# Will this change to a Trainium2 kernel pass its check?

The kernel runs 3 model parts in a row (pe, gru, lumina) on the 8 cores of one Trainium2 chip. It is written with Tile and Bass and kept as a source tree under src/, which a build step joins into one file. The check builds it, runs it in the instruction-level simulator with the race detector on, and compares the outputs with a reference. The source before the change passes.

## The change

~~~diff
--- a/src/pe/attention.py
+++ b/src/pe/attention.py
@@ -1,6 +1,5 @@
 from concourse import mybir
 from src.common import attend
-from src.common.warm import warm
 from src.pe import config as c
 AF = mybir.ActivationFunctionType
 BLOCKS = (512, 768, 1024, 0, 256)
@@ -18,10 +17,8 @@
     b, i, (at, w) = p // 6, p % 6 // 3, CHUNKS[p % 3]
     u = use(p)
     s.mx.wait(nc.tensor, u - 1)
-    if p == 0:
-        s.ht.wait(nc.tensor, 10)
-        s.qb.wait(nc.tensor, 6)
-        s.vv.wait(nc.tensor, 5)
+    s.ht.wait(nc.tensor, 10)
+    s.qb.wait(nc.tensor, 5)
     s.ro.wait(nc.tensor, 12 if b else 10)
     q = slice(128 * tile(b, i), 128 * tile(b, i) + 128)
     for h, x in enumerate(AB):
@@ -58,6 +55,8 @@
     s.ex.wait(nc.tensor, n - 1)
     if n == 0:
         s.t1.wait(nc.tensor, 6)
+        s.qb.wait(nc.tensor, 6)
+        s.vv.wait(nc.tensor, 5)
         s.fr.wait(nc.tensor, 6)
     q = slice(BLOCKS[b], BLOCKS[b] + Q)
     for kt in range(2):
@@ -103,10 +102,7 @@
         s.nd.up(attend.weigh(nc, out, cut(ps), cut(rc)))
 def programs(nc, a, t, k, s):
     n_blocks = len(BLOCKS)
-    pairs = iter(range(6 * n_blocks))
-    for _ in range(6):
-        score_pair(nc, a, t, s, next(pairs))
-        warm(nc, a, t, 3)
+    pairs = iter(range(6, 6 * n_blocks))
     turn_maxima(nc, a, t, k, s, 0)
     scores(nc, a, t, s, 0)
     for n in range(PER * n_blocks):
@@ -126,7 +122,9 @@
         if n % PER == PER - 1:
             invert(nc, a, t, s, n // PER)
     for b in range(n_blocks):
-        for p in range(6 * b, 6 * b + 6):
+        if b == 0:
+            negate(nc, t, s, 0)
+        for p in range(6 * b, 6 * b + 6) if b else ():
             max_pair(nc, a, t, s, p)
             if p % 6 == 3:
                 negate(nc, t, s, 2 * b)
--- a/src/pe/front.py
+++ b/src/pe/front.py
@@ -3,10 +3,11 @@
 from src.lumina import load as l_load
 from src.pe import attention, ln_a, load, proj, qkv
 from src.pe import config as c
-PE = """H12 T0 H3 T1 H2 B K0 T2 Q0 T3 V0 c0 c1 T4 c2 V1 c3 T5 c4 c5 K1 k0 T6 Q1 q0 T7 V2 k1 T8 q1 V3 T9 K2 Q2
-        k2 V4 q2"""
-ACT = "W T0 T1 B K0 D0 T2 Q0 D1 T3 V0 c0 c1 T4 c2 V1 c3 T5 c4 c5 K1 T6 Q1 T7 V2 T8 V3 T9 K2 Q2 V4"
-DVE = "S0 G0 S1 N0 G1 A W S2 N1 G2 S3 N2 G3 S4 N3 G4 S5 N4 G5 S6 N5 G6 S7 N6 G7 S8 N7 G8 S9 N8 G9 k0 q0 N9 k1 q1 k2 q2"
+PE = """H12 T0 H3 T1 H2 B K0 T2 Q0 T3 V0 c0 c1 T4 c2 c3 T5 c4 c5 K1 k0 T6 Q1 q0 T7 V1 k1 T8 q1 T9 K2 k2
+        P0 V2 P1 V3 P2 Q2 P3 V4 q2 P4 H2 P5 H2"""
+ACT = "W T0 T1 B K0 D0 T2 Q0 D1 T3 V0 c0 c1 T4 c2 c3 T5 c4 c5 K1 T6 Q1 T7 V1 T8 T9 K2 V2 V3 Q2 V4"
+DVE = """S0 G0 S1 N0 G1 A W S2 N1 G2 S3 N2 G3 S4 N3 G4 S5 N4 G5 S6 N5 G6 S7 N6 G7 S8 N7 G8 S9 N8 G9 k0 q0 N9 k1 q1 k2
+         M0 M1 M2 M3 q2 M4 M5"""
 UNIT = {"K": lambda g: 2 * g, "Q": lambda g: 2 * g + 1}
 def steps(order):
     for step in order.split():
@@ -32,6 +33,8 @@
                 warm(nc, a, t, i, 6)
             elif op == "c":
                 qkv.table_block(nc, a, t, k, s, i)
+            elif op == "P":
+                attention.score_pair(nc, a, t, s, i)
             elif op == "V":
                 qkv.values(nc, a, t, s, i)
             elif op in "KQ":
@@ -60,6 +63,8 @@
                 ln_a.aggregate(nc, t, s, i)
             elif op == "N":
                 ln_a.normalize(nc, t, s, i)
+            elif op == "M":
+                attention.max_pair(nc, a, t, s, i)
             elif op == "A":
                 ln_a.gain(nc, t, s, stream, tk)
             elif op == "W":
~~~

## Review

The diff moves score_pair and max_pair of block 0 from src/pe/attention.py into the PE and DVE order strings of src/pe/front.py. What do the unchanged lines of attention.py set for score_pair, max_pair, turn_maxima and their semaphores?

~~~text
$ cat -n src/pe/attention.py | sed -n '1,80p'
1	from concourse import mybir
2	from src.common import attend
3	from src.common.warm import warm
4	from src.pe import config as c
5	AF = mybir.ActivationFunctionType
6	BLOCKS = (512, 768, 1024, 0, 256)
7	Q, PER = 256, 5
8	CHUNKS = ((0, 512), (512, 512), (1024, 256))
9	SPREAD = ((1, 0), (1, 0), (1, 1), (1, 1), (0, 0))
10	AB = ("A", "B")
11	def head(h):
12	    return slice(64 * h, 64 * h + 64)
13	def tile(b, i):
14	    return BLOCKS[b] // 128 + i
15	def use(p):
16	    return 2 * p + p // 6
17	def score_pair(nc, a, t, s, p):
18	    b, i, (at, w) = p // 6, p % 6 // 3, CHUNKS[p % 3]
19	    u = use(p)
20	    s.mx.wait(nc.tensor, u - 1)
21	    if p == 0:
22	        s.ht.wait(nc.tensor, 10)
23	        s.qb.wait(nc.tensor, 6)
24	        s.vv.wait(nc.tensor, 5)
25	    s.ro.wait(nc.tensor, 12 if b else 10)
26	    q = slice(128 * tile(b, i), 128 * tile(b, i) + 128)
27	    for h, x in enumerate(AB):
28	        last = nc.tensor.matmul(a.bank((u + h) % 3, w), lhsT=t["Q" + x][head(h), q], rhs=t["K" + x][head(h), at : at + w], start=True, stop=True)
29	    s.s.up(last)
30	def max_pair(nc, a, t, s, p):
31	    s.s.wait(nc.vector, p + 1)
32	    i = p // 3
33	    for h in range(2):
34	        s.mx.up(attend.maxima(nc, a.bank((use(p) + h) % 3, CHUNKS[p % 3][1]), t["mx"][:, i % 2, h, p % 3 : p % 3 + 1]))
35	def negate(nc, t, s, i):
36	    s.mx.wait(nc.vector, use(3 * i + 2) + 2)
37	    s.nm.up(attend.negate(nc, t["mx"][:, i % 2, :, :], t["nmx"][:, tile(i // 2, i % 2), :]))
38	def turn_maxima(nc, a, t, k, s, b):
39	    u = use(6 * b + 5) + 2
40	    s.mx.wait(nc.tensor, u - 2)
41	    s.nm.wait(nc.tensor, 2 * b + 2)
42	    for i in range(2):
43	        for h in range(2):
44	            row = slice(64 - 64 * h, 65 - 64 * h)
45	            last = nc.tensor.transpose(a.bank_bf(u % 3, 128, rows=row, at=128 * i), t["nmx"][:, tile(b, i), h : h + 1], k.ident)
46	    s.nt.up(last)
47	def store_maxima(nc, a, t, s, b):
48	    u = use(6 * b + 5) + 2
49	    s.nt.wait(nc.vector, b + 1)
50	    s.fr.wait(nc.vector, 6)
51	    for h, x in enumerate(AB):
52	        row = slice(64 - 64 * h, 65 - 64 * h)
53	        last = nc.vector.tensor_copy(t["Q" + x][row, BLOCKS[b] : BLOCKS[b] + Q], a.bank_bf(u % 3, 256, rows=row))
54	    s.mx.up(last)
55	def scores(nc, a, t, s, n):
56	    b, pair = n // PER, 4 + 2 * (n % 2)
57	    s.mx.wait(nc.tensor, use(6 * b + 5) + 3)
58	    s.ex.wait(nc.tensor, n - 1)
59	    if n == 0:
60	        s.t1.wait(nc.tensor, 6)
61	        s.fr.wait(nc.tensor, 6)
62	    q = slice(BLOCKS[b], BLOCKS[b] + Q)
63	    for kt in range(2):
64	        j = 2 * (n % PER) + kt
65	        for h, x in enumerate(AB):
66	            last = nc.tensor.matmul(a.bank(pair + h, Q, at=Q * kt), lhsT=t["K" + x][:, 128 * j : 128 * j + 128], rhs=t["Q" + x][:, q], start=True, stop=True)
67	    s.st2.up(last)
68	def exponentials(nc, a, t, s, n):
69	    s.st2.wait(nc.scalar, n + 1)
70	    s.po.wait(nc.scalar, n - 2)
71	    s.ex.up(nc.scalar.activation(t["PT"][:, n % 3, :], a.bank(4 + 2 * (n % 2), 1024), AF.Exp, scale=c.SCALE))
72	def weigh(nc, a, t, s, n):
73	    b = n // PER
74	    s.ex.wait(nc.tensor, n + 1)
75	    if n % PER == 0:
76	        s.nd.wait(nc.tensor, 2 * b)
77	    for kt in range(2):
78	        j = 2 * (n % PER) + kt
79	        for h in range(2):
80	            last = nc.tensor.matmul(a.bank(3, Q, at=Q * h), lhsT=t["V"][:, j, 64 * h : 64 * h + 128], rhs=t["PT"][:, n % 3, 512 * h + Q * kt : 512 * h + Q * kt + Q],
~~~

score_pair writes banks 0 to 2 through (u+h) mod 3 after mx of u-1 and reads QA, QB, KA, KB; max_pair reads those banks after s of p+1; scores uses banks 4 to 7. What do the loops of front.py place ahead of and behind the new P and M steps on each engine?

~~~text
$ cat -n src/pe/front.py | sed -n '1,80p'
1	from src.common.sems import sems
2	from src.common.warm import warm
3	from src.lumina import load as l_load
4	from src.pe import attention, ln_a, load, proj, qkv
5	from src.pe import config as c
6	PE = """H12 T0 H3 T1 H2 B K0 T2 Q0 T3 V0 c0 c1 T4 c2 V1 c3 T5 c4 c5 K1 k0 T6 Q1 q0 T7 V2 k1 T8 q1 V3 T9 K2 Q2
7	        k2 V4 q2"""
8	ACT = "W T0 T1 B K0 D0 T2 Q0 D1 T3 V0 c0 c1 T4 c2 V1 c3 T5 c4 c5 K1 T6 Q1 T7 V2 T8 V3 T9 K2 Q2 V4"
9	DVE = "S0 G0 S1 N0 G1 A W S2 N1 G2 S3 N2 G3 S4 N3 G4 S5 N4 G5 S6 N5 G6 S7 N6 G7 S8 N7 G8 S9 N8 G9 k0 q0 N9 k1 q1 k2 q2"
10	UNIT = {"K": lambda g: 2 * g, "Q": lambda g: 2 * g + 1}
11	def steps(order):
12	    for step in order.split():
13	        yield step[0], int(step[1:] or 0)
14	def section(tc, a, t, k, ins, stream):
15	    nc = tc.nc
16	    s = sems(tc, "pf", "vt vec bm be ws st ag ve rs hr tr ht cd ct cs pj qb rt t1 qc ro fr pv vv s mx nm nt st2 ex po ln rc nd pp wo fin")
17	    done = {}
18	    a.used.clear()
19	    with tc.tile_critical(name="pe_front", done=done):
20	        tk = load.first(nc, t, ins, stream)
21	        nc.scalar.preload_act_table_set("natural_log_exp_and_others")
22	        tk |= load.second(nc, t, ins, stream, tk)
23	        for i in range(c.TILES):
24	            ln_a.rstd(nc, t, k, s, i)
25	        qkv.frame(nc, t, s)
26	        for op, i in steps(PE):
27	            if op == "T":
28	                ln_a.transpose(nc, a, t, k, s, i)
29	            elif op == "B":
30	                ln_a.biases(nc, a, t, s, stream, tk)
31	            elif op == "H":
32	                warm(nc, a, t, i, 6)
33	            elif op == "c":
34	                qkv.table_block(nc, a, t, k, s, i)
35	            elif op == "V":
36	                qkv.values(nc, a, t, s, i)
37	            elif op in "KQ":
38	                qkv.project(nc, a, t, s, UNIT[op](i))
39	            else:
40	                qkv.rotate(nc, a, t, k, s, UNIT[op.upper()](i))
41	        for op, i in steps(ACT):
42	            if op == "D":
43	                qkv.duplicate(nc, t, s, stream, tk, i)
44	            elif op == "W":
45	                ln_a.scale_weights(nc, t, s, stream, tk, nc.scalar, range(3))
46	            elif op == "T":
47	                ln_a.evacuate(nc, a, t, s, i)
48	            elif op == "B":
49	                ln_a.store_biases(nc, a, t, s, stream, tk)
50	            elif op == "c":
51	                qkv.store_block(nc, a, t, s, i)
52	            elif op == "V":
53	                qkv.store_values(nc, a, t, s, i)
54	            else:
55	                qkv.add_bias(nc, a, t, s, UNIT[op](i))
56	        for op, i in steps(DVE):
57	            if op == "S":
58	                ln_a.stats(nc, t, s, stream, tk, i)
59	            elif op == "G":
60	                ln_a.aggregate(nc, t, s, i)
61	            elif op == "N":
62	                ln_a.normalize(nc, t, s, i)
63	            elif op == "A":
64	                ln_a.gain(nc, t, s, stream, tk)
65	            elif op == "W":
66	                ln_a.scale_weights(nc, t, s, stream, tk, nc.vector, range(3, 8))
67	            else:
68	                qkv.combine(nc, a, t, s, UNIT[op.upper()](i))
69	        attention.programs(nc, a, t, k, s)
70	        s.vv.wait(nc.sync, 5)
71	        s.ro.wait(nc.sync, 12)
72	        tk["w_down"] = load.down(nc, t, ins, stream, 1)
73	        tk |= l_load.modulation(nc, t, ins, stream)
74	        proj.fold_scale(nc, t, s, stream, tk)
75	        for eng in (nc.vector, nc.scalar, nc.tensor, nc.gpsimd):
76	            s.fin.up(eng.drain(fusable=True))
77	        done[(s.fin.sem, 4)] = a.touched()
78	    return tk
~~~

The diff also moves V1 to V3 and Q2 in the PE order, V1 to V3 in the ACT order, and q2 behind M3 in the DVE order. Which banks, semaphores and waits does qkv.py use for values, table_block and its rotary steps?

~~~text
$ cat -n src/pe/qkv.py | sed -n '1,80p'
1	from concourse import mybir
2	from src.common import rope
3	from src.pe import config as c
4	AF = mybir.ActivationFunctionType
5	ALU = mybir.AluOpType
6	def unit(m):
7	    at, n = c.GROUPS[m // 2]
8	    return (0 if m % 2 else 1), at, n, ("QA", "QB") if m % 2 else ("KA", "KB")
9	def frame(nc, t, s):
10	    s.rs.wait(nc.gpsimd, c.TILES)
11	    jobs = [(name, slice(half, half + 64), 0.0) for name, half in (("QA", 64), ("QB", 0), ("KA", 64), ("KB", 0))]
12	    for name, rows, value in jobs + [("KA", slice(64, 65), 1.0), ("KB", slice(0, 1), 1.0)]:
13	        s.fr.wait(nc.gpsimd, s.fr.n)
14	        s.fr.up(nc.gpsimd.memset(t[name][rows, :], value))
15	def duplicate(nc, t, s, stream, tk, j):
16	    for ticket in tk["cs"][3 * j : 3 * j + 3]:
17	        stream.need(nc.scalar, ticket)
18	    for h in range(2):
19	        s.cd.up(rope.duplicate(nc, t["csrow"], t["csdup"], c.TILES, j, h))
20	def block(x):
21	    return x // 3, *((0, 4, 0), (512, 4, 4), (1024, 2, 8))[x % 3]
22	def table_block(nc, a, t, k, s, x):
23	    j, at, w, tile = block(x)
24	    s.cd.wait(nc.tensor, 2 * j + 2)
25	    s.cs.wait(nc.tensor, x - 1)
26	    for n in range(w):
27	        last = rope.transpose(nc, t["csdup"], j, tile + n, w, n, k.ident, a.bank(4 + x % 2, 128 * w))
28	    s.ct.up(last)
29	def store_block(nc, a, t, s, x):
30	    j, at, w, _ = block(x)
31	    s.ct.wait(nc.scalar, x + 1)
32	    s.cs.up(nc.scalar.copy(t[("cosT", "sinT")[j]][:, at : at + 128 * w], a.bank(4 + x % 2, 128 * w)))
33	def project(nc, a, t, s, m):
34	    col, at, n, _ = unit(m)
35	    s.ws.wait(nc.tensor, 8)
36	    s.ht.wait(nc.tensor, (at + n) // 128)
37	    s.qb.wait(nc.tensor, m - 1)
38	    ps = a.bank(2 + m % 2, n)
39	    for ch in range(c.K):
40	        last = nc.tensor.matmul(ps, lhsT=t["wqkv"][:, col, ch, :], rhs=t["hT"][:, ch, at : at + n], start=ch == 0, stop=ch == c.K - 1)
41	    s.pj.up(last)
42	def add_bias(nc, a, t, s, m):
43	    col, at, n, _ = unit(m)
44	    s.be.wait(nc.scalar, 2)
45	    s.pj.wait(nc.scalar, m + 1)
46	    s.qb.up(nc.scalar.activation(t["qk0"][:, col, at : at + n], a.bank(2 + m % 2, n), AF.Identity, bias=t["beff"][:, col : col + 1]))
47	def rotate(nc, a, t, k, s, m):
48	    col, at, n, _ = unit(m)
49	    s.qb.wait(nc.tensor, m + 1)
50	    s.cs.wait(nc.tensor, 6)
51	    s.t1.wait(nc.tensor, m - 1)
52	    s.rt.up(nc.tensor.matmul(a.bank(4 + m % 2, n), lhsT=k.rot, rhs=t["qk0"][:, col, at : at + n], start=True, stop=True))
53	def combine(nc, a, t, s, m):
54	    col, at, n, names = unit(m)
55	    cols = slice(at, at + n)
56	    q, tmp = t["qk0"][:, col, cols], t["rope_tmp"][:, m % 2, 0:n]
57	    s.cs.wait(nc.vector, 6)
58	    s.rt.wait(nc.vector, m + 1)
59	    s.t1.up(nc.vector.tensor_tensor(out=tmp, in0=a.bank(4 + m % 2, n), in1=t["sinT"][:, cols], op=ALU.mult))
60	    s.qc.up(nc.vector.tensor_tensor(out=q, in0=q, in1=t["cosT"][:, cols], op=ALU.mult))
61	    s.qc.wait(nc.vector, m + 1)
62	    for h, name in enumerate(names):
63	        rows = slice(64 * h, 64 * h + 64)
64	        s.ro.up(nc.vector.tensor_tensor(out=t[name][rows, cols], in0=q[rows], in1=tmp[rows], op=ALU.add))
65	def values(nc, a, t, s, v):
66	    s.ws.wait(nc.tensor, 8)
67	    s.ht.wait(nc.tensor, 2 * v + 2)
68	    s.be.wait(nc.tensor, 3)
69	    s.vv.wait(nc.tensor, v - 1)
70	    for i in range(2):
71	        ps = a.bank(6 + v % 2, 128, at=128 * i)
72	        for ch in range(c.K):
73	            nc.tensor.matmul(ps, lhsT=t["hT"][:, ch, 128 * (2 * v + i) : 128 * (2 * v + i) + 128], rhs=t["wqkv"][:, 2, ch, :], start=ch == 0, stop=False)
74	        last = nc.tensor.matmul(ps, lhsT=t["ones"][0:1, :], rhs=t["bvrow"][:, :], start=False, stop=True)
75	    s.pv.up(last)
76	def store_values(nc, a, t, s, v):
77	    s.pv.wait(nc.scalar, v + 1)
78	    out = t["V"][:, 2 * v : 2 * v + 2, :].rearrange("p n (x d) -> p n x d", x=3)[:, :, 0::2, :]
79	    s.vv.up(nc.scalar.copy(out, a.bank(6 + v % 2, 256).rearrange("p (n x d) -> p n x d", n=2, x=2)))
~~~

qkv.py lines 66 to 79 put V4 in bank 6 (6 plus 4 mod 2), read by scalar in store_values; the H2 steps after P4 and P5 may overwrite a bank still being read. Which bank does warm write, and does it wait?

~~~text
$ grep -rnE . src/common/warm.py
1:def warm(nc, a, t, n, bank=7, times=4):
2:    ones = t["ones"][:, :].unsqueeze(1).broadcast_to([128, times, 128])
3:    for _ in range(n):
4:        last = nc.tensor.matmul(a.bank(bank, 128 * times).rearrange("p (n c) -> p n c", n=times), lhsT=t["ones"][:, :], rhs=ones, start=True, stop=True)
5:    return last
~~~

The counts in ht, qb, mx and ro decide P steps: how does the semaphore helper count an up and skip a wait?

~~~text
$ grep -rnE . src/common/sems.py
1:class Sem:
2:    def __init__(self, tc, name):
3:        self.sem = tc.alloc_semaphore(name)
4:        self.n = 0
5:        self.seen = {}
6:    def up(self, inst, by=1):
7:        inst.then_inc(self.sem, by)
8:        self.n += by
9:        return self.n
10:    def wait(self, engine, value):
11:        key = str(engine.engine)
12:        if value > self.seen.get(key, 0):
13:            engine.wait_ge(self.sem, value)
14:            self.seen[key] = value
15:def sems(tc, prefix, names):
16:    space = type("Sems", (), {})()
17:    for name in names.split():
18:        setattr(space, name, Sem(tc, f"{prefix}_{name}"))
19:    return space
~~~

The T and B steps in the PE order may use banks 0 to 2 as well, which the P steps then write. Which banks do transpose and biases of ln_a.py use, and who reads them under which semaphore?

~~~text
$ cat -n src/pe/ln_a.py | sed -n '1,80p'
1	from concourse import mybir
2	from src.common import norm
3	from src.pe import config as c
4	AF = mybir.ActivationFunctionType
5	ALU = mybir.AluOpType
6	def gain(nc, t, s, stream, tk):
7	    stream.need(nc.vector, tk["gb"][0])
8	    s.vec.up(nc.vector.tensor_copy(t["gain"][:, :], t["gb_a"][:, 0, :]))
9	def biases(nc, a, t, s, stream, tk):
10	    pe = nc.tensor
11	    for ticket in [tk["gb"][1]] + tk["w"] + [tk["bv"]]:
12	        stream.need(pe, ticket)
13	    b_a = t["gb_a"][:, 1, :]
14	    for m in range(2):
15	        for ch in range(c.K):
16	            pe.matmul(a.bank(7, 1, at=m), lhsT=t["wraw"][:, m, ch, :], rhs=b_a[:, ch : ch + 1], start=ch == 0, stop=ch == c.K - 1)
17	    row = a.bank(7, 128, rows=slice(0, 1), at=64)
18	    for ch in range(c.K):
19	        pe.matmul(row, lhsT=b_a[:, ch : ch + 1], rhs=t["wraw"][:, 2, ch, :], start=ch == 0, stop=False)
20	    s.bm.up(pe.matmul(row, lhsT=t["ones"][0:1, 0:1], rhs=t["bvraw"][:, :], start=False, stop=True))
21	def store_biases(nc, a, t, s, stream, tk):
22	    for ticket in tk["bqk"]:
23	        stream.need(nc.scalar, ticket)
24	    s.bm.wait(nc.scalar, 1)
25	    for m in range(2):
26	        s.be.up(nc.scalar.activation(t["beff"][:, m : m + 1], a.bank(7, 1, at=m), AF.Identity, bias=t["bqk"][:, m : m + 1]))
27	    s.be.up(nc.scalar.copy(t["bvrow"][:, :], a.bank(7, 128, rows=slice(0, 1), at=64)))
28	def scale_weights(nc, t, s, stream, tk, eng, chunks):
29	    s.vec.wait(eng, 1)
30	    for ticket in tk["w"]:
31	        stream.need(eng, ticket)
32	    for ch in chunks:
33	        out, w, g = t["wqkv"][:, :, ch, :], t["wraw"][:, :, ch, :], t["gain"][:, ch : ch + 1]
34	        if eng is nc.scalar:
35	            s.ws.up(eng.activation(out, w, AF.Copy, scale=g))
36	        else:
37	            s.ws.up(eng.tensor_scalar(out, w, g, None, ALU.mult))
38	def stats(nc, t, s, stream, tk, i):
39	    stream.need(nc.vector, tk["x", i])
40	    raw = t["raw"][:, i % 2, :]
41	    for j in range(2):
42	        s.st.up(nc.vector.bn_stats(out=raw[:, 6 * j : 6 * j + 6], in_=t["x"][:, i, 512 * j : 512 * j + 512]))
43	def aggregate(nc, t, s, i):
44	    s.st.wait(nc.vector, 2 * i + 2)
45	    s.ag.up(nc.vector.bn_aggr(out=t["mv"][:, i, :], in_=t["raw"][:, i % 2, :]))
46	def rstd(nc, t, k, s, i):
47	    s.ag.wait(nc.gpsimd, i + 1)
48	    s.rs.up(norm.rstd(nc, t["mv"][:, i, 1:2], t["rs"][:, i : i + 1], k.mhalf[:, 0:1], c.EPS, s.ve))
49	def normalize(nc, t, s, i):
50	    s.rs.wait(nc.vector, i + 1)
51	    s.tr.wait(nc.vector, i - 2)
52	    s.hr.up(norm.normalize(nc, t[f"hrow{i % 3}"][:, :], t["x"][:, i, :], t["mv"][:, i, 0:1], t["rs"][:, i : i + 1]))
53	def transpose(nc, a, t, k, s, i):
54	    s.hr.wait(nc.tensor, i + 1)
55	    s.ht.wait(nc.tensor, i - 1)
56	    ps, h = a.bank_bf(i % 2), t[f"hrow{i % 3}"]
57	    for ch in range(c.K):
58	        last = nc.tensor.transpose(ps[:, 128 * ch : 128 * ch + 128], h[:, ch :: c.K], k.ident)
59	    s.tr.up(last)
60	def evacuate(nc, a, t, s, i):
61	    s.tr.wait(nc.scalar, i + 1)
62	    ps = a.bank_bf(i % 2).rearrange("p (c r) -> p c r", c=c.K)
63	    s.ht.up(nc.scalar.copy(t["hT"][:, :, 128 * i : 128 * i + 128], ps))
~~~

warm.py line 4 writes 512 columns of the given bank with no wait, and front.py line 32 passes bank 6. sems.py skips a wait for a value no higher than one the same engine has already waited for; transpose uses banks 0 and 1. Where are tiles mx and nmx placed?

~~~text
$ grep -rnE '"n?mx"|\bmx\b|rope_tmp|qk0|\bhT\b' src
src/pe/front.py:16:    s = sems(tc, "pf", "vt vec bm be ws st ag ve rs hr tr ht cd ct cs pj qb rt t1 qc ro fr pv vv s mx nm nt st2 ex po ln rc nd pp wo fin")
src/pe/plan.py:4:    "hT": ("A", 20480, (128, 8, 1280), BF),
src/pe/plan.py:10:    "qk0": ("A", 57344, (128, 2, 1280), BF),
src/pe/plan.py:24:    "mx": ("D", 3776, (128, 2, 2, 3), F32),
src/pe/plan.py:35:    "rope_tmp": ("D", 32768, (128, 2, 512), BF),
src/pe/plan.py:37:    "nmx": ("D", 25600, (128, 10, 2), BF),
src/pe/ln_a.py:63:    s.ht.up(nc.scalar.copy(t["hT"][:, :, 128 * i : 128 * i + 128], ps))
src/pe/attention.py:20:    s.mx.wait(nc.tensor, u - 1)
src/pe/attention.py:34:        s.mx.up(attend.maxima(nc, a.bank((use(p) + h) % 3, CHUNKS[p % 3][1]), t["mx"][:, i % 2, h, p % 3 : p % 3 + 1]))
src/pe/attention.py:36:    s.mx.wait(nc.vector, use(3 * i + 2) + 2)
src/pe/attention.py:37:    s.nm.up(attend.negate(nc, t["mx"][:, i % 2, :, :], t["nmx"][:, tile(i // 2, i % 2), :]))
src/pe/attention.py:40:    s.mx.wait(nc.tensor, u - 2)
src/pe/attention.py:45:            last = nc.tensor.transpose(a.bank_bf(u % 3, 128, rows=row, at=128 * i), t["nmx"][:, tile(b, i), h : h + 1], k.ident)
src/pe/attention.py:54:    s.mx.up(last)
src/pe/attention.py:57:    s.mx.wait(nc.tensor, use(6 * b + 5) + 3)
src/pe/qkv.py:40:        last = nc.tensor.matmul(ps, lhsT=t["wqkv"][:, col, ch, :], rhs=t["hT"][:, ch, at : at + n], start=ch == 0, stop=ch == c.K - 1)
src/pe/qkv.py:46:    s.qb.up(nc.scalar.activation(t["qk0"][:, col, at : at + n], a.bank(2 + m % 2, n), AF.Identity, bias=t["beff"][:, col : col + 1]))
src/pe/qkv.py:52:    s.rt.up(nc.tensor.matmul(a.bank(4 + m % 2, n), lhsT=k.rot, rhs=t["qk0"][:, col, at : at + n], start=True, stop=True))
src/pe/qkv.py:56:    q, tmp = t["qk0"][:, col, cols], t["rope_tmp"][:, m % 2, 0:n]
src/pe/qkv.py:73:            nc.tensor.matmul(ps, lhsT=t["hT"][:, ch, 128 * (2 * v + i) : 128 * (2 * v + i) + 128], rhs=t["wqkv"][:, 2, ch, :], start=ch == 0, stop=False)
src/lumina/attention.py:29:def row_max(nc, a, q, keys, n_keys, tile, mx, out, bank):
src/lumina/attention.py:34:        nc.vector.tensor_reduce(out=mx[:, j : j + 1], in_=ps, axis=AX.X, op=ALU.max)
src/lumina/attention.py:35:    nc.vector.tensor_reduce(out=out, in_=mx[:, 0 : len(steps)], axis=AX.X, op=ALU.max, negate=True)
~~~

The H2 write to bank 6 may race store_values of V4, which reads bank 6. Which line of src/ defines bank(), which maps a number to PSUM bytes?

~~~text
$ grep -rnE 'def (bank|bank_bf|touched)|used' src
src/pe/front.py:18:    a.used.clear()
src/pe/back.py:8:    a.used.clear()
src/common/arena.py:9:    def __init__(self, used):
src/common/arena.py:11:        self.used = used
src/common/arena.py:13:        self.used.add(name)
src/common/arena.py:22:        self.used = set()
src/common/arena.py:23:        self.t = Tensors(self.used)
src/common/arena.py:34:    def bank(self, i, cols=BANK, rows=slice(0, 128), at=0):
src/common/arena.py:37:        self.used.add(i // 2)
src/common/arena.py:39:    def bank_bf(self, i, cols=2 * BANK, rows=slice(0, 128), at=0):
src/common/arena.py:47:    def touched(self, *but):
src/common/arena.py:48:        names = [n for n in self.used if n not in but]
~~~

The semaphore vv is waited for by values and, in the changed text, by scores. Which lines of src/pe hold the increments and waits of vv, and could any stand between V4 and the H2 after P4?

~~~text
$ grep -rnE 's\.(vv|pv)\.' src/pe
src/pe/front.py:70:        s.vv.wait(nc.sync, 5)
src/pe/attention.py:24:        s.vv.wait(nc.tensor, 5)
src/pe/qkv.py:69:    s.vv.wait(nc.tensor, v - 1)
src/pe/qkv.py:75:    s.pv.up(last)
src/pe/qkv.py:77:    s.pv.wait(nc.scalar, v + 1)
src/pe/qkv.py:79:    s.vv.up(nc.scalar.copy(out, a.bank(6 + v % 2, 256).rearrange("p (n x d) -> p n x d", n=2, x=2)))
~~~

vv is waited for by the tensor engine in qkv.py line 69 and attention.py line 24, the latter moved by the diff into scores. plan.py gives mx at pool D offset 3776 and nmx at D 25600; the M steps now write mx from the front order, while negate in programs still writes nmx, for block 0 after M5. Which tiles of pool D overlap these bytes?

~~~text
$ cat -n src/pe/plan.py | sed -n '1,60p'
1	from src.common.arena import BF, F32
2	PLAN = {
3	    "x": ("A", 0, (128, 10, 1024), BF),
4	    "hT": ("A", 20480, (128, 8, 1280), BF),
5	    "wraw": ("A", 40960, (128, 3, 8, 128), BF),
6	    "wqkv": ("A", 47104, (128, 3, 8, 128), BF),
7	    "hrow0": ("A", 53248, (128, 1024), BF),
8	    "hrow1": ("A", 55296, (128, 1024), BF),
9	    "hrow2": ("D", 30720, (128, 1024), BF),
10	    "qk0": ("A", 57344, (128, 2, 1280), BF),
11	    "csrow": ("A", 62464, (128, 2, 10, 32), BF),
12	    "w_down": ("A", 0, (128, 32, 1024), BF),
13	    "w_up": ("B", 0, (128, 8, 4096), BF),
14	    "w_o": ("C", 0, (128, 8, 1024), BF),
15	    "csdup": ("D", 19456, (128, 2, 10, 128), BF),
16	    "vec": ("D", 3136, (128, 48), F32),
17	    "gain": ("D", 3328, (128, 8), F32),
18	    "bqk": ("D", 3872, (128, 2), BF),
19	    "gb_a": ("D", 3424, (128, 2, 8), BF),
20	    "mv": ("D", 3456, (128, 16, 2), F32),
21	    "rs": ("D", 3584, (128, 16), F32),
22	    "beff": ("D", 3648, (128, 4), F32),
23	    "raw": ("D", 3680, (128, 2, 12), F32),
24	    "mx": ("D", 3776, (128, 2, 2, 3), F32),
25	    "tiny": ("D", 3840, (128, 4), F32),
26	    "cosT": ("D", 4096, (128, 1280), BF),
27	    "sinT": ("D", 6656, (128, 1280), BF),
28	    "QA": ("D", 9216, (128, 1280), BF),
29	    "QB": ("D", 11776, (128, 1280), BF),
30	    "KA": ("D", 28160, (128, 1280), BF),
31	    "KB": ("D", 61440, (128, 1280), BF),
32	    "V": ("D", 14336, (128, 10, 192), BF),
33	    "bvrow": ("D", 18176, (1, 128), BF),
34	    "bvraw": ("D", 18432, (1, 128), BF),
35	    "rope_tmp": ("D", 32768, (128, 2, 512), BF),
36	    "PT": ("D", 19456, (128, 3, 1024), BF),
37	    "nmx": ("D", 25600, (128, 10, 2), BF),
38	    "rc": ("D", 30720, (128, 2, 256), F32),
39	    "send_g": ("D", 34816, (128, 8, 96), BF),
40	    "send_e": ("D", 36352, (128, 8, 64), BF),
41	    "recv_g": ("D", 37376, (128, 8, 96), BF),
42	    "recv_e": ("D", 38912, (128, 8, 64), BF),
43	    "xo_g": ("D", 39936, (96, 1024), BF),
44	    "xo_e": ("D", 41984, (128, 512), BF),
45	    "bc_g": ("D", 43008, (128, 4, 1024), BF),
46	    "bc_e": ("D", 51200, (128, 4, 512), BF),
47	    "xb_g": ("D", 55296, (96, 1024), F32),
48	    "xb_e": ("D", 59392, (128, 512), F32),
49	    "h2T": ("D", 61440, (128, 8, 160), BF),
50	    "ones": ("D", 64000, (128, 128), BF),
51	    "vrow": ("D", 64256, (48, 128), BF),
52	    "hid": ("D", 4096, (128, 32, 160), BF),
53	    "bb_g": ("D", 19456, (96, 1024), F32),
54	    "bb_e": ("D", 23552, (128, 512), F32),
55	    "h2_g": ("D", 25600, (96, 1024), BF),
56	    "h2_e": ("D", 27648, (128, 512), BF),
57	    "y_g": ("D", 28672, (96, 1024), BF),
58	    "y_e": ("D", 30720, (128, 512), BF),
59	}
~~~

The grep named arena.py lines 34 and 39 for bank() and bank_bf(). Does a bank number select one fixed 2 KB PSUM bank, so that bank 6 of warm and of values is the same memory?

~~~text
$ cat -n src/common/arena.py | sed -n '1,60p'
1	from concourse import mybir
2	BF = mybir.dt.bfloat16
3	F32 = mybir.dt.float32
4	SIZE = {BF: 2, F32: 4}
5	REGIONS = {"A": (0, 65536), "B": (65536, 65536), "C": (131072, 16384), "D": (147456, 65344)}
6	TOTAL = 212800
7	BANK = 512
8	class Tensors(dict):
9	    def __init__(self, used):
10	        super().__init__()
11	        self.used = used
12	    def __getitem__(self, name):
13	        self.used.add(name)
14	        return super().__getitem__(name)
15	class Arena:
16	    def __init__(self, nc):
17	        self.nc = nc
18	        base = -(-nc.sbuf_base // 32) * 32
19	        self.slab = nc.alloc_sbuf_tensor("arena_slab", [128, TOTAL], mybir.dt.uint8)
20	        self.base = base
21	        self.pairs = [nc.alloc_psum_tensor(f"banks{2 * i}{2 * i + 1}", [128, 2 * BANK], F32) for i in range(4)]
22	        self.used = set()
23	        self.t = Tensors(self.used)
24	    def place(self, plan):
25	        for name, (region, offset, shape, dtype) in plan.items():
26	            start, room = REGIONS[region]
27	            size = SIZE[dtype]
28	            for n in shape[1:]:
29	                size *= n
30	            assert offset % 32 == 0 and offset + size <= room, (name, offset, size, room)
31	            assert name not in self.t, name
32	            self.t[name] = self.nc.alloc_sbuf_tensor_at(name, list(shape), dtype, offset=self.base + start + offset)
33	        return self.t
34	    def bank(self, i, cols=BANK, rows=slice(0, 128), at=0):
35	        start = BANK * (i % 2) + at
36	        assert start + cols <= 2 * BANK
37	        self.used.add(i // 2)
38	        return self.pairs[i // 2][rows, start : start + cols]
39	    def bank_bf(self, i, cols=2 * BANK, rows=slice(0, 128), at=0):
40	        return self.bank(i, cols // 2, rows, at // 2).bitcast(BF)
41	    def whole(self, *names):
42	        out = []
43	        for n in names:
44	            x = self.pairs[n] if isinstance(n, int) else dict.__getitem__(self.t, n)
45	            out.append(x[tuple(slice(None) for _ in x.shape)])
46	        return out
47	    def touched(self, *but):
48	        names = [n for n in self.used if n not in but]
49	        return self.whole(*sorted(names, key=str))
~~~

arena.py lines 34 to 38 map a number to one fixed slice, so bank 6 is the same memory for warm and values; plan.py keeps mx and nmx apart from raw, csdup and PT. No tensor wait for vv 5 was read between V4 and H2. Will the check report H2 against store_values of V4?

## Verdict

1. The change puts block 0's P and M steps into the front orders, moves V1 to V3, and replaces warm (default bank 7) after each pair by H2 after P4 and P5. front.py line 32 passes bank 6; warm.py line 4 writes its 512 columns without a wait.
2. Banks 0 to 2: ht 10 covers the evacuation of T8 and T9, qb 5 covers K2's add_bias in bank 2 (m=4), and mx u-1 orders reuse among pairs.
3. Operands: ro 10 covers k0, q0, k1, q1, k2; block 0 reads Q columns 512 to 767. Q2 writes from 1024 on if GROUPS follows the table blocks (likely).
4. Memory: mx (D 3776, 48 bytes) ends before tiny at 3840; nmx at 25600 follows csdup and PT.
5. Blocking: q2 precedes P4 on the tensor engine, and vector q2 follows M3, which P4 needs. No cycle was found. scores waits for vv 5 before banks 4 to 7.
6. Deciding risk: V4 fills bank 6 (6 + 4 mod 2) and scalar store_values reads it (qkv.py 71, 79). Formerly vv 5 in pair 0 preceded warm. Now H2 follows V4, q2 and P4: q2 waits for qb 6, but scalar Q2 precedes V4; P4 waits for mx 7, P5 for mx 9, neither after that read. vv 5 comes in scores, after both H2 steps. The write to bank 6 is unordered with the scalar read, so a data race is expected.

Forecast: data race.

## The check

~~~text
tile_stack_pe_gru_lumina.py: 40 modules, 1527 lines
E   concourse.bass_interp.WorkerRaceCondition: Worker process crashed during simulation: 1 (exit code 1), 2 (exit code 1), 3 (exit code 1), 4 (exit code 1), 5 (exit code 1), 6 (exit code 1), 7 (exit code 1), 8 (exit code 1)
E   Worker 1 raised bass_rust.PsumBankConflict: PSUM bank conflict (core 0): PE WRITE(banks67) and the earlier Activation READ(banks67) both use PSUM bank 6, partitions 0-31, and nothing orders them: the earlier instruction is Activation instruction #43 and engine PE is only synchronized with Activation instructions through #42. Two engines may not access one 2048-byte PSUM bank within the same 32-partition quadrant at the same time, reads included and whether or not their bytes overlap (here partitions 0-127 on Activation and 0-127 on PE): the bank is one single-ported RAM per partition and the hardware does not arbitrate. On trn2 the NEFF runs to completion and NRT reports TRAINIUM_NC_ERROR_TYPE_PSUM_COLLISION (NRT_EXEC_COMPLETED_WITH_ERR, code 1004), a colliding read can return corrupted data and a colliding Activation or DVE write is mostly dropped; measured for every pairing of a PE write, an Activation read or write and a DVE read or write in one block, clean across quadrants and across banks. Order the two with a semaphore wait, or put them on different banks. (neuron-cc's sch
E   Prior Instruction I-738 : ACT TensorCopy wait:S[pf_pv]>=5 out=[dt.bfloat16@timed_kernel/V_137_set+1536:[[1920, 128], [192, 2], [128, 2], [1, 64]]] in=[dt.float32@banks67_set:[[1024, 128], [1, 256]]]  update:S[pf_vv]++1 layer=timed_kernel
E   Current Instruction I-654 :  PE Matmult out=[dt.float32@banks67_set:[[1024, 128], [1, 512]]] in=[dt.bfloat16@timed_kernel/ones_155_set:[[128, 128], [0, 4], [1, 128]], dt.bfloat16@timed_kernel/ones_155_set:[[128, 128], [1, 128]]] start_tensor_calc=True stop_tensor_calc=True tile_size=(128, 128) tile_position=(0, 0)  layer=timed_kernel
E   Prior READ AP: PhysicalAccessPattern(ap=[[1024, 128], [1, 256]], offset=0, dtype=dt.float32, dynamic_ap_info=None, memref='banks67', memsetref='banks67_set', shape_register=None, bass_ap=None)
E   Current WRITE AP: PhysicalAccessPattern(ap=[[1024, 128], [1, 512]], offset=0, dtype=dt.float32, dynamic_ap_info=None, memref='banks67', memsetref='banks67_set', shape_register=None, bass_ap=None)
E   Prior Instruction Traceback:
E     File "test_sim_stack_pe_gru_lumina.py", line 1161, in test_tile_stack_pe_gru_lumina
E       _rtest()
E     File "test_sim_stack_pe_gru_lumina.py", line 867, in test_tile_stack_pe_gru_lumina
E       _ret = tile_stack_pe_gru_lumina_kernel(tc, ins, outs)
E     File "src/main.py:8, in tile_stack_pe_gru_lumina_kernel
E       schedule__run(tc, ins, outs)
E     File "src/schedule.py:32, in schedule__run
E       tk = pe_front__section(tc, a, t, k, ins, stream)
E     File "src/pe/front.py:56, in pe_front__section
E       pe_qkv__store_values(nc, a, t, s, i)
E     File "src/pe/qkv.py:79, in pe_qkv__store_values
E       s.vv.up(nc.scalar.copy(out, a.bank(6 + v % 2, 256).rearrange("p (n x d) -> p n x d", n=2, x=2)))
E   Current Instruction Traceback:
E     File "test_sim_stack_pe_gru_lumina.py", line 1161, in test_tile_stack_pe_gru_lumina
E       _rtest()
E     File "test_sim_stack_pe_gru_lumina.py", line 867, in test_tile_stack_pe_gru_lumina
E       _ret = tile_stack_pe_gru_lumina_kernel(tc, ins, outs)
E     File "src/main.py:8, in tile_stack_pe_gru_lumina_kernel
E       schedule__run(tc, ins, outs)
E     File "src/schedule.py:32, in schedule__run
E       tk = pe_front__section(tc, a, t, k, ins, stream)
E     File "src/pe/front.py:33, in pe_front__section
E       common_warm__warm(nc, a, t, i, 6)
E     File "src/common/warm.py:4, in common_warm__warm
E       last = nc.tensor.matmul(a.bank(bank, 128 * times).rearrange("p (n c) -> p n c", n=times), lhsT=t["ones"][:, :], rhs=ones, start=True, stop=True)
E   (The other workers' errors are in this exception's `raised`, and on stderr.)
1 failed
~~~

## Finding the cause

The output shows a PE warm write to bank 6 unordered with Activation instruction 43, the V4 copy, with PE ordered through 42. Bank 7 may cure it. What runs before the front section in schedule.py that may use bank 7?

~~~text
$ grep -rnE . src/schedule.py
1:from src.common import exchange
2:from src.common.arena import BF, Arena
3:from src.common.consts import Consts
4:from src.common.stream import Stream
5:from src.gru import drive, recur
6:from src.gru import load as gru_load
7:from src.gru import out as gru_out
8:from src.gru.plan import PLAN as GRU_PLAN
9:from src.lumina import attention as l_attention
10:from src.lumina import fold, ln, mod
11:from src.lumina import load as l_load
12:from src.lumina import mlp as l_mlp
13:from src.lumina import out as l_out
14:from src.lumina import proj as l_proj
15:from src.lumina import qkv as l_qkv
16:from src.lumina.plan import EARLY as LUMINA_EARLY
17:from src.lumina.plan import PLAN as LUMINA_PLAN
18:from src.pe import back, front, load
19:from src.pe import out as pe_out
20:from src.pe.plan import PLAN as PE_PLAN
21:def run(tc, ins, outs):
22:    nc = tc.nc
23:    pid = nc.sync.partition_id()
24:    a = Arena(nc)
25:    k = Consts(tc, a)
26:    t = a.place(PE_PLAN)
27:    a.place(LUMINA_EARLY)
28:    nc.vector.memset(t["ones"][:, :], 1.0)
29:    nc.vector.memset(t["V"][:, :, 64:128], 1.0)
30:    k.early(nc)
31:    stream = Stream(tc)
32:    tk = front.section(tc, a, t, k, ins, stream)
33:    tc.no_sync_barrier()
34:    load.own_rows(nc, t, ins, pid)
35:    k.late(nc)
36:    exchange.scatter(tc, [(t["recv_g"][:, :, :], t["send_g"][:, :, :]), (t["recv_e"][:, :, :], t["send_e"][:, :, :])])
37:    back.section(tc, a, t, k, ins, stream, tk)
38:    flat = mod.gather(tc, t)
39:    pe_out.send(tc, t, outs[0])
40:    gru_layer(tc, a, k, t, ins, outs)
(83 lines in all)
~~~

For H steps in bank 7, the users of banks 6 and 7 matter. Which bank calls in src/pe name these banks?

~~~text
$ grep -rnE 'bank(_bf)?\(|warm\(' src
src/pe/proj.py:27:                last = nc.tensor.matmul(a.bank(n, rows=slice(0, 96)), lhsT=t["recv_g"][:, ch, :], rhs=t["w_o"][:, ch, 512 * n : 512 * n + 512], start=ch == 0, stop=ch == 7)
src/pe/proj.py:32:                last = nc.tensor.matmul(a.bank(2, rows=slice(64 * n, 64 * n + 64)), lhsT=t["recv_e"][:, ch, :], rhs=t["w_o"][:, ch, 512 * n : 512 * n + 512], start=ch == 0, stop=ch == 7)
src/pe/proj.py:39:    s.xa.up(nc.vector.tensor_tensor(out=xb, in0=a.bank(n if own == "g" else 2, rows=rows), in1=xb, op=ALU.add))
src/pe/mlp.py:19:    ps = a.bank(UP_BANKS[m % 4], 160)
src/pe/mlp.py:25:    s.ge.up(nc.scalar.activation(t["hid"][:, m, :], a.bank(UP_BANKS[m % 4], 160), AF.Gelu_apprx_tanh, bias=t["vec"][:, 16 + m : 17 + m]))
src/pe/mlp.py:32:        last = nc.tensor.matmul(a.bank(2 + n, rows=slice(0, 96)), lhsT=t["hid"][:, m, 0:96], rhs=t["w_down"][:, m, 512 * n : 512 * n + 512], start=i == 0, stop=i == M - 1)
src/pe/mlp.py:37:        last = nc.tensor.matmul(a.bank(6, rows=slice(64 * n, 64 * n + 64)), lhsT=t["hid"][:, m, 96:160], rhs=t["w_down"][:, m, 512 * n : 512 * n + 512], start=i == 0, stop=i == M - 1)
src/pe/mlp.py:45:    s.fy.up(nc.vector.tensor_tensor(out=tmp, in0=a.bank(2 + n if own == "g" else 6, rows=rows), in1=bc(t, own, 2)[:, cols], op=ALU.mult))
src/pe/front.py:33:                warm(nc, a, t, i, 6)
src/pe/ln_m.py:11:    s.vt.up(nc.tensor.transpose(a.bank_bf(3, 48, at=64), t["vrow"][:, :], k.ident[0:48, 0:48]))
src/pe/ln_m.py:14:    s.vec.up(nc.scalar.copy(t["vec"][:, :], a.bank_bf(3, 48, at=64)))
src/pe/ln_m.py:32:    s.fm.up(norm.fold_mix(nc, a.bank(3, 2), k.mix2, mv(t, "e")))
src/pe/ln_m.py:35:    s.fo.up(nc.vector.tensor_copy(mv(t, "e"), a.bank(3, 2)))
src/pe/ln_m.py:52:            ps = a.bank_bf(4 + ch // 5, 96, at=128 * (ch % 5))
src/pe/ln_m.py:60:            last = nc.tensor.transpose(a.bank_bf(3 - j // 2, 128, at=128 * (j % 2)), h[:, 128 * j : 128 * j + 128], k.ident)
src/pe/ln_m.py:75:            scale(nc, t, s, eng, ch, t["h2T"][:, ch, 0:96], a.bank_bf(4 + ch // 5, 96, at=128 * (ch % 5)))
src/pe/ln_m.py:80:                scale(nc, t, s, eng, 4 * f + j, t["h2T"][:, 4 * f + j, 96:160], a.bank_bf(3 - j // 2, 64, at=128 * (j % 2) + 64 * f))
src/pe/ln_a.py:16:            pe.matmul(a.bank(7, 1, at=m), lhsT=t["wraw"][:, m, ch, :], rhs=b_a[:, ch : ch + 1], start=ch == 0, stop=ch == c.K - 1)
src/pe/ln_a.py:17:    row = a.bank(7, 128, rows=slice(0, 1), at=64)
src/pe/ln_a.py:26:        s.be.up(nc.scalar.activation(t["beff"][:, m : m + 1], a.bank(7, 1, at=m), AF.Identity, bias=t["bqk"][:, m : m + 1]))
src/pe/ln_a.py:27:    s.be.up(nc.scalar.copy(t["bvrow"][:, :], a.bank(7, 128, rows=slice(0, 1), at=64)))
src/pe/ln_a.py:56:    ps, h = a.bank_bf(i % 2), t[f"hrow{i % 3}"]
src/pe/ln_a.py:62:    ps = a.bank_bf(i % 2).rearrange("p (c r) -> p c r", c=c.K)
src/pe/attention.py:25:        last = nc.tensor.matmul(a.bank((u + h) % 3, w), lhsT=t["Q" + x][head(h), q], rhs=t["K" + x][head(h), at : at + w], start=True, stop=True)
src/pe/attention.py:31:        s.mx.up(attend.maxima(nc, a.bank((use(p) + h) % 3, CHUNKS[p % 3][1]), t["mx"][:, i % 2, h, p % 3 : p % 3 + 1]))
src/pe/attention.py:42:            last = nc.tensor.transpose(a.bank_bf(u % 3, 128, rows=row, at=128 * i), t["nmx"][:, tile(b, i), h : h + 1], k.ident)
src/pe/attention.py:50:        last = nc.vector.tensor_copy(t["Q" + x][row, BLOCKS[b] : BLOCKS[b] + Q], a.bank_bf(u % 3, 256, rows=row))
src/pe/attention.py:65:            last = nc.tensor.matmul(a.bank(pair + h, Q, at=Q * kt), lhsT=t["K" + x][:, 128 * j : 128 * j + 128], rhs=t["Q" + x][:, q], start=True, stop=True)
src/pe/attention.py:70:    s.ex.up(nc.scalar.activation(t["PT"][:, n % 3, :], a.bank(4 + 2 * (n % 2), 1024), AF.Exp, scale=c.SCALE))
src/pe/attention.py:79:            last = nc.tensor.matmul(a.bank(3, Q, at=Q * h), lhsT=t["V"][:, j, 64 * h : 64 * h + 128], rhs=t["PT"][:, n % 3, 512 * h + Q * kt : 512 * h + Q * kt + Q],
src/pe/attention.py:87:        s.ln.up(attend.log_sums(nc, a.bank(3, Q, rows=head(1 - h), at=Q * h), rc[head(h)]))
src/pe/attention.py:94:        ps, rc = a.bank(3, Q, rows=head(h), at=Q * h), t["rc"][head(h), b % 2, :]
src/pe/qkv.py:27:        last = rope.transpose(nc, t["csdup"], j, tile + n, w, n, k.ident, a.bank(4 + x % 2, 128 * w))
src/pe/qkv.py:32:    s.cs.up(nc.scalar.copy(t[("cosT", "sinT")[j]][:, at : at + 128 * w], a.bank(4 + x % 2, 128 * w)))
src/pe/qkv.py:38:    ps = a.bank(2 + m % 2, n)
src/pe/qkv.py:46:    s.qb.up(nc.scalar.activation(t["qk0"][:, col, at : at + n], a.bank(2 + m % 2, n), AF.Identity, bias=t["beff"][:, col : col + 1]))
src/pe/qkv.py:52:    s.rt.up(nc.tensor.matmul(a.bank(4 + m % 2, n), lhsT=k.rot, rhs=t["qk0"][:, col, at : at + n], start=True, stop=True))
src/pe/qkv.py:59:    s.t1.up(nc.vector.tensor_tensor(out=tmp, in0=a.bank(4 + m % 2, n), in1=t["sinT"][:, cols], op=ALU.mult))
src/pe/qkv.py:71:        ps = a.bank(6 + v % 2, 128, at=128 * i)
src/pe/qkv.py:79:    s.vv.up(nc.scalar.copy(out, a.bank(6 + v % 2, 256).rearrange("p (n x d) -> p n x d", n=2, x=2)))
(87 lines in all)
~~~

The claim that Q2 writes from column 1024 on was left as likely. What do GROUPS and the other constants of src/pe/config.py hold?

~~~text
$ grep -rnE . src/pe/config.py
1:ROWS, D, HEADS, HEAD, HIDDEN = 1280, 1024, 16, 64, 4096
2:TILES = ROWS // 128
3:K = D // 128
4:EPS = 1e-5
5:SCALE = 0.125
6:FIRST = 512
7:G, E = 96, 64
8:STEPS, SEQ = 6, 16
9:GROUPS = ((0, 256), (256, 512), (768, 512))
~~~

The traceback names front.py line 33 for the warm call and line 56 for the V4 copy in the changed text. How do the changed lines of front.py read?

~~~text
$ cat -n src/pe/front.py | sed -n '1,45p'
1	from src.common.sems import sems
2	from src.common.warm import warm
3	from src.lumina import load as l_load
4	from src.pe import attention, ln_a, load, proj, qkv
5	from src.pe import config as c
6	PE = """H12 T0 H3 T1 H2 B K0 T2 Q0 T3 V0 c0 c1 T4 c2 c3 T5 c4 c5 K1 k0 T6 Q1 q0 T7 V1 k1 T8 q1 T9 K2 k2
7	        P0 V2 P1 V3 P2 Q2 P3 V4 q2 P4 H2 P5 H2"""
8	ACT = "W T0 T1 B K0 D0 T2 Q0 D1 T3 V0 c0 c1 T4 c2 c3 T5 c4 c5 K1 T6 Q1 T7 V1 T8 T9 K2 V2 V3 Q2 V4"
9	DVE = """S0 G0 S1 N0 G1 A W S2 N1 G2 S3 N2 G3 S4 N3 G4 S5 N4 G5 S6 N5 G6 S7 N6 G7 S8 N7 G8 S9 N8 G9 k0 q0 N9 k1 q1 k2
10	         M0 M1 M2 M3 q2 M4 M5"""
11	UNIT = {"K": lambda g: 2 * g, "Q": lambda g: 2 * g + 1}
12	def steps(order):
13	    for step in order.split():
14	        yield step[0], int(step[1:] or 0)
15	def section(tc, a, t, k, ins, stream):
16	    nc = tc.nc
17	    s = sems(tc, "pf", "vt vec bm be ws st ag ve rs hr tr ht cd ct cs pj qb rt t1 qc ro fr pv vv s mx nm nt st2 ex po ln rc nd pp wo fin")
18	    done = {}
19	    a.used.clear()
20	    with tc.tile_critical(name="pe_front", done=done):
21	        tk = load.first(nc, t, ins, stream)
22	        nc.scalar.preload_act_table_set("natural_log_exp_and_others")
23	        tk |= load.second(nc, t, ins, stream, tk)
24	        for i in range(c.TILES):
25	            ln_a.rstd(nc, t, k, s, i)
26	        qkv.frame(nc, t, s)
27	        for op, i in steps(PE):
28	            if op == "T":
29	                ln_a.transpose(nc, a, t, k, s, i)
30	            elif op == "B":
31	                ln_a.biases(nc, a, t, s, stream, tk)
32	            elif op == "H":
33	                warm(nc, a, t, i, 6)
34	            elif op == "c":
35	                qkv.table_block(nc, a, t, k, s, i)
36	            elif op == "P":
37	                attention.score_pair(nc, a, t, s, i)
38	            elif op == "V":
39	                qkv.values(nc, a, t, s, i)
40	            elif op in "KQ":
41	                qkv.project(nc, a, t, s, UNIT[op](i))
42	            else:
43	                qkv.rotate(nc, a, t, k, s, UNIT[op.upper()](i))
44	        for op, i in steps(ACT):
45	            if op == "D":
~~~

schedule.py puts k.early ahead of front.section, and GROUPS puts Q2 at columns 768 to 1279, so the earlier likely figure of 1024 was wrong but still clear of 512 to 767. Do the lines of consts.py, with early, touch PSUM?

~~~text
$ grep -rnE . src/common/consts.py
1:from concourse import mybir
2:from src.common.arena import BF, F32
3:ALU = mybir.AluOpType
4:AX = mybir.AxisListType
5:MATS = ("ident", "rot", "head_mean", "pick0", "pick1")
6:FOLDS = ("mix2", "mix4")
7:PLAN = {
8:    "cst": ("D", 0, (128, 5, 128), BF),
9:    "ident32": ("D", 1280, (128, 128), F32),
10:    "gmix": ("D", 1792, (128, 2, 128), F32),
11:    "mhalf": ("D", 2816, (128, 16), F32),
12:    "eps": ("D", 2880, (128, 8), F32),
13:}
14:class Consts:
15:    def __init__(self, tc, arena):
16:        nc = tc.nc
17:        t = arena.place(PLAN)
18:        self.t = t
19:        i32 = t["ident32"]
20:        nc.gpsimd.memset(i32[:, :], 0.0)
21:        nc.gpsimd.affine_select(out=i32[:, :], in_=i32[:, :], compare_op=ALU.not_equal, fill=1.0, base=0, pattern=[[-1, 128]], channel_multiplier=1)
22:        nc.vector.tensor_copy(self.ident, i32[:, :])
23:        nc.vector.memset(t["mhalf"][:, :], -0.5)
24:        nc.vector.memset(t["eps"][:, :], 1e-6)
25:    def __getattr__(self, name):
26:        if name in MATS:
27:            return self.t["cst"][:, MATS.index(name), :]
28:        if name in FOLDS:
29:            return self.t["gmix"][:, FOLDS.index(name), :]
30:        return self.t[{"eps6": "eps"}.get(name, name)]
31:    def early(self, nc):
32:        i32 = self.ident32
33:        nc.vector.tensor_copy(self.rot[:, 1::2], i32[:, 0::2])
34:        nc.vector.tensor_scalar(self.rot[:, 0::2], i32[:, 1::2], -1.0, None, ALU.mult)
35:    def late(self, nc):
36:        i32 = self.ident32
37:        for i in range(2):
38:            nc.gpsimd.memset(self.head_mean[64 * i : 64 * i + 64, 64 - 64 * i : 128 - 64 * i], 0.0)
39:            nc.gpsimd.memset(self.head_mean[64 * i : 64 * i + 64, 64 * i : 64 * i + 64], 1.0 / 64)
40:        nc.vector.memset(self.pick0[:, 0:32], 0.0)
(51 lines in all)
~~~

The printed consts.py lines show SBUF tiles in early, no PSUM bank; the last 11 lines of that file were not printed. Bank 7 was last read by the V3 copy, which precedes Q2 in the ACT order, and q2 waits for qb 6. Does warm in its default bank 7 end the conflict?

The message names a PE warm matmul writing bank 6 and the earlier Activation copy of V4 reading it (qkv.py line 79, wait pv 5), with PE ordered after Activation only through instruction 42. In the PE order of front.py line 7, V4 fills bank 6 (6 + 4 mod 2), then q2, P4 and H2 follow; line 33 passes bank 6 to warm. q2 waits for qb 6, raised by Q2, and the ACT order on line 8 has Q2 before V4. The changed line 7 set it off by placing H2 after V4 without vv 5. In bank 7 the last reader is the V3 copy, ahead of Q2 on the scalar engine, so qb 6 covers it. The first warm steps precede biases on the same tensor engine.

~~~diff
--- a/src/pe/front.py
+++ b/src/pe/front.py
@@ -30,7 +30,7 @@
             elif op == "B":
                 ln_a.biases(nc, a, t, s, stream, tk)
             elif op == "H":
-                warm(nc, a, t, i, 6)
+                warm(nc, a, t, i)
             elif op == "c":
                 qkv.table_block(nc, a, t, k, s, i)
             elif op == "P":
~~~

The kernel likely passes: H2 after P4 and P5 writes bank 7, whose V3 read is ordered by qb 6 through q2, and bank 6 is next written by scores after vv 5. The early H steps come before biases writes bank 7.

~~~text
tile_stack_pe_gru_lumina.py: 40 modules, 1527 lines
Relative error of output 0 in the simulator: 3.135e-03
Relative error of output 1 in the simulator: 4.352e-03
Relative error of output 2 in the simulator: 4.836e-03
1 passed
~~~

## Why

In the changed src/pe/front.py, the tensor order puts H2 after V4, q2 and P4, and line 33 sends warm to PSUM bank 6. V4 fills that bank, and store_values reads it on the scalar engine. q2 waits for qb 6, raised by Q2's add_bias, but the scalar order has Q2 before V4; the tensor engine first awaits vv 5 in scores, after both H2 steps. The run raised PsumBankConflict on bank 6: PE was synchronized with Activation through #42, and the V4 copy is #43. With only warm's bank changed to 7, the check passed.

For the warm matmuls between V4 and the first scores, the order failed where the last scalar read of their bank came after the last scalar instruction awaited, and held where it came no later (vv 5 before the change, qb 6 in the passing version).

Read before the verdict: src/pe/attention.py:1-80, src/pe/front.py:1-80, src/pe/qkv.py:1-80, src/pe/ln_a.py:1-80, src/pe/plan.py:1-60, src/common/arena.py:1-60.
